# Will this change to a Trainium2 kernel pass its check?

The kernel runs 3 model parts in a row (pe, gru, lumina) on the 8 cores of one Trainium2 chip. It is written with Tile and Bass and kept as a source tree under src/, which a build step joins into one file. The check builds it, runs it in the instruction-level simulator with the race detector on, and compares the outputs with a reference. The source before the change passes.

## The change

~~~diff
--- a/src/common/consts.py
+++ b/src/common/consts.py
@@ -2,10 +2,7 @@
 import ml_dtypes
 from src.common.names import ALU, BF, F32, P
 ROWS = (
-    ("k_ident", 0, (P, P), BF, "start", "end"),
-    ("k_turn", 256, (P, P), BF, "start", "end"),
-    ("k_head", 512, (P, P), BF, "start", "end"),
-    ("k_ones", 768, (P, P), BF, "start", "end"),
+    ("k_mats", 0, (P, 4, P), BF, "start", "end"),
     ("k_minus", 1024, (P, P), F32, "start", "end"),
     ("k_neghalf", 3200, (P, 1), F32, "start", "end"),
     ("k_eps", 3232, (P, 4), F32, "start", "end"),
@@ -17,12 +14,13 @@
         turn[i + 1, i], turn[i, i + 1] = -1.0, 1.0
     head[:64, :64] = head[64:, 64:] = 1.0 / 64
     return np.concatenate([ident, turn, head, np.ones((P, P))], axis=1).astype(ml_dtypes.bfloat16)
+def name_matrices(sb):
+    sb.k_ident, sb.k_turn, sb.k_head, sb.k_ones = (sb.k_mats[:, i] for i in range(4))
 def load(k, batch):
     nc, sb = k.nc, k.sb
     packed = nc.inline_tensor(tables(), name="const_tables")
     minus = nc.inline_tensor((-np.eye(P)).astype(np.float32), name="const_minus")
-    for i, t in enumerate((sb.k_ident, sb.k_turn, sb.k_head, sb.k_ones)):
-        batch.load(nc.scalar, t[:, :], packed[:, i * P : (i + 1) * P])
+    batch.load(nc.scalar, sb.k_mats[:, :, :].rearrange("p a b -> p (a b)"), packed[:, :])
     batch.load(nc.scalar, sb.k_minus[:, :], minus[:, :])
     nc.gpsimd.memset(sb.k_neghalf[:, :], -0.5)
     for i, eps in enumerate(EPS_COLS):
--- a/src/common/norm.py
+++ b/src/common/norm.py
@@ -10,7 +10,8 @@
     k.act.after(k.pe, mark)
     m = k.act.mark(nc.scalar.activation(out=ln, in_=k.sb.bank(bank)[:, 0:n], func=ACT.Ln, scale=1.0 / width, bias=eps))
     k.act.after(k.act, m)
-    return k.act.mark(nc.scalar.activation(out=rstd, in_=ln, func=ACT.Exp, scale=-0.5))
+    m = k.act.mark(nc.scalar.activation(out=rstd, in_=ln, func=ACT.Exp, scale=-0.5))
+    return m
 def feature_norm(k, x, x_mark, parts, c, sq, ln, rstd, chunks, n, width, eps, banks, out, gain, bias, free=None):
     nc, sb = k.nc, k.sb
     total = sums(k, parts, banks[0], n)
--- a/src/common/rope.py
+++ b/src/common/rope.py
@@ -22,14 +22,15 @@
     cos = sin = done = turned = None
 def rotate(k, raw, raw_mark, n, cos, sin, bank, bank_free, t1, t2, before, outs, adder):
     nc, sb, r = k.nc, k.sb, Turn()
+    r.adder = adder
     ps = sb.bank(bank)[:, 0:n]
     for line in (k.pe, k.pool):
         line.after(*raw_mark)
     k.pe.after(*bank_free)
     r.turned = k.pe.mark(nc.tensor.matmul(ps, lhsT=sb.k_turn[:, :], rhs=raw, start=True, stop=True))
     if before:
-        k.pool.after(adder, before.done)
-        k.dve.after(adder, before.done)
+        k.pool.after(before.adder, before.done)
+        k.dve.after(before.adder, before.done)
     r.cos = k.pool.mark(nc.gpsimd.tensor_mul(t1, raw, cos))
     k.dve.after(k.pe, r.turned)
     r.sin = k.dve.mark(nc.vector.tensor_mul(t2, ps, sin))
--- a/src/common/vectors.py
+++ b/src/common/vectors.py
@@ -1,30 +1,29 @@
 from src.common.names import ALU, BF, F32, P
-EARLY = (("pe_g_a", 8), ("pe_b_a", 8), ("pe_b_q", 1), ("pe_b_k", 1))
-LATE = (
+LIST = (
     ("pe_b_o", 8), ("pe_ls_a", 8), ("pe_g_m", 8), ("pe_b_m", 8), ("pe_b_down", 8), ("pe_ls_m", 8), ("pe_b_up", 32),
     ("lumina_b_mod", 9), ("lumina_cond", 12),
 )
 HEADS = (("lumina_gq", "lumina_g_qn", "lumina_g_qn"), ("lumina_gk", "lumina_g_kn", "lumina_g_kn"), ("lumina_gqk", "lumina_g_qn", "lumina_g_kn"))
 COL, _n = {}, 0
-for _name, _rows in (*EARLY, *LATE):
+for _name, _rows in LIST:
     COL[_name] = (_n, _rows)
     _n += _rows
 for _name, _a, _b in HEADS:
     COL[_name] = (_n, 1)
     _n += 1
-N_EARLY, N_ALL = sum(n for _, n in EARLY), _n
+N_ALL = _n
 ROWS = (
-    ("v_early", 1536, (32, P), BF, "start", "qkv"),
-    ("v_late", 1792, (P, P), BF, "start", "att"),
+    ("v_rows", 1792, (P, P), BF, "start", "att"),
     ("v_cols", 2048, (P, P), F32, "start", "end"),
     ("v_bols", 2560, (P, 8), F32, "start", "end"),
     ("v_bdls", 2592, (P, 8), F32, "start", "end"),
     ("v_ba", 2624, (P, 8), BF, "start", "end"),
+    ("v_ga", 1536, (P, 8), BF, "start", "end"),
+    ("v_gaf", 1568, (P, 8), F32, "start", "end"),
     ("v_cqk", 2656, (P, 2), F32, "start", "end"),
-    ("v_bv", 2688, (1, P), BF, "start", "end"),
-    ("v_st", 2976, (P, 3, 2, 6), F32, "start", "end"),
-    ("v_mv", 3136, (P, 3, 2), F32, "start", "end"),
-    ("v_rs", 3168, (P, 3), F32, "start", "end"),
+    ("v_st", 1600, (P, 3, 2, 6), F32, "start", "end"),
+    ("v_mv", 1760, (P, 3, 2), F32, "start", "end"),
+    ("v_rs", 3840, (P, 3), F32, "start", "end"),
 )
 def col(k, name, i=0, count=1):
     at, rows = COL[name]
@@ -34,37 +33,28 @@
     flat = ap[:, :].flatten() if len(ap.shape) == 2 else ap[:]
     return flat.rearrange("(r p) -> r p", p=P)
 def load_early(k, batch):
-    at = 0
-    for name, n in EARLY:
-        batch.load(k.nc.sync, k.sb.v_early[at : at + n, :], rows_of(k.ins[name]))
-        at += n
-    batch.load(k.nc.sync, k.sb.v_bv[:, :], k.ins["pe_b_v"][:].rearrange("(r p) -> r p", r=1))
+    sb, ins, engine = k.sb, k.ins, k.nc.scalar
+    batch.load(engine, sb.v_ga[:, :], ins["pe_g_a"][:].rearrange("(p c) -> p c", c=8))
+    batch.load(engine, sb.v_ba[:, :], ins["pe_b_a"][:].rearrange("(p c) -> p c", c=8))
+    for i, name in enumerate(("pe_b_q", "pe_b_k", "pe_b_v")):
+        batch.load(engine, sb.v_bqkv[:, i], ins[name][:].rearrange("(r p) -> r p", r=1))
 def load_late(k, batch):
-    ins, engine = k.ins, k.nc.gpsimd
-    for name, n in LATE:
-        at = COL[name][0] - N_EARLY
-        batch.load(engine, k.sb.v_late[at : at + n, :], rows_of(ins[name]))
+    ins, engine = k.ins, k.nc.sync
+    for name, n in LIST:
+        batch.load(engine, k.sb.v_rows[COL[name][0] : COL[name][0] + n, :], rows_of(ins[name]))
     for name, a, b in HEADS:
-        at = COL[name][0] - N_EARLY
+        at = COL[name][0]
         for i, src in enumerate((a, b)):
-            batch.load(engine, k.sb.v_late[at : at + 1, 64 * i : 64 * i + 64], ins[src][:].rearrange("(r p) -> r p", r=1))
-def turn_early(k, batch, bank):
+            batch.load(engine, k.sb.v_rows[at : at + 1, 64 * i : 64 * i + 64], ins[src][:].rearrange("(r p) -> r p", r=1))
+def turn(k, batch, bank, free):
     nc, sb = k.nc, k.sb
-    ps = sb.bank_bf(bank)[:, 0:N_EARLY]
-    batch.done(k.pe)
-    m = k.pe.mark(nc.tensor.transpose(ps, sb.v_early[0:N_EARLY, :], sb.k_ident[0:N_EARLY, 0:N_EARLY]))
-    k.dve.after(k.pe, m)
-    nc.vector.tensor_copy(sb.v_ba[:, :], ps[:, 8:16])
-    return k.dve.mark(nc.vector.tensor_copy(sb.v_cols[:, 0:N_EARLY], ps))
-def turn_late(k, batch, bank, free):
-    nc, sb = k.nc, k.sb
-    n = N_ALL - N_EARLY
+    n = N_ALL
     ps = sb.bank_bf(bank)[:, 0:n]
     batch.done(k.pe)
     k.pe.after(*free)
-    m = k.pe.mark(nc.tensor.transpose(ps, sb.v_late[0:n, :], sb.k_ident[0:n, 0:n]))
+    m = k.pe.mark(nc.tensor.transpose(ps, sb.v_rows[0:n, :], sb.k_ident[0:n, 0:n]))
     k.dve.after(k.pe, m)
-    m = k.dve.mark(nc.vector.tensor_copy(sb.v_cols[:, N_EARLY:N_ALL], ps))
+    m = k.dve.mark(nc.vector.tensor_copy(sb.v_cols[:, 0:n], ps))
     k.dve.after(k.dve, m)
     nc.vector.tensor_mul(sb.v_bols[:, :], col(k, "pe_b_o", 0, 8), col(k, "pe_ls_a", 0, 8))
     return k.dve.mark(nc.vector.tensor_mul(sb.v_bdls[:, :], col(k, "pe_b_down", 0, 8), col(k, "pe_ls_m", 0, 8)))
--- a/src/main.py
+++ b/src/main.py
@@ -18,6 +18,7 @@
         self.stream, self.x = Stream(tc, self.sp), Exchange(tc, nc)
         self.up_done = {}
         self.sb = Arena(tc.nc, [*consts.ROWS, *vectors.ROWS, *pe_plan.ROWS, *gru_plan.ROWS, *lumina_plan.ROWS])
+        consts.name_matrices(self.sb)
 def input_shard_spec():
     by_column = (None, EIGHT)
     by_row = (EIGHT, None)
--- a/src/pe/attention.py
+++ b/src/pe/attention.py
@@ -12,9 +12,9 @@
     _, _, t0, n, _, _ = CHUNKS[j]
     tiles = n // P
     def unit(h, t, i):
-        q = sb.pe_qa[0:64, h, t0 + t * P : t0 + (t + 1) * P]
+        q = sb.pe_qa[:, h, t0 + t * P : t0 + (t + 1) * P]
         k0, width = PIECES[i]
-        softmax.max_unit(k, s.max_ring, q, sb.pe_ka[0:64, h], k0, width, sb.pe_m2[:, j % 2, h * 4 + t, i : i + 1])
+        softmax.max_unit(k, s.max_ring, q, sb.pe_ka[:, h], k0, width, sb.pe_m2[:, j % 2, h * 4 + t, i : i + 1])
     def finish():
         k.dve.after(*s.max_ring.read[s.max_ring.count - 1])
         for h in range(2):
@@ -34,7 +34,7 @@
             t, h = units[i]
             k.pe.after(k.act, s.rows[j, h])
             free = (k.pe, s.weighed.get((j - 1, t, h)))
-            scored[i] = softmax.score_unit(k, s.score_ring, sb.pe_qa[0:65, h, t0 : t0 + n], sb.pe_ka[0:65, h, t * P : (t + 1) * P], n, SCALE, probs[h][:, t, 0:n], free)
+            scored[i] = softmax.score_unit(k, s.score_ring, sb.pe_qa[:, h, t0 : t0 + n], sb.pe_ka[:, h, t * P : (t + 1) * P], n, SCALE, probs[h][:, t, 0:n], free)
         if beside:
             beside.pop(0)()
         if i >= 2:
@@ -56,10 +56,14 @@
         s.divided[j, h] = k.dve.mark(nc.vector.tensor_mul(sb.pe_mix[mine, :, own : own + each], src, rec))
     k.pool.after(k.dve, s.divided[j, 1])
     k.x.scatter(f"mix{j}", sb.pe_mixall[:, :, own : own + each], sb.pe_mix[:, :, own : own + each])
-def run(k, p, x_mark):
+def run(k, p):
     s = State()
-    k.pe.after(k.pool, p.turns[len(CHUNKS) - 1, 1].done)
-    k.pe.after(k.dve, x_mark)
+    last = len(CHUNKS) - 1
+    for i in range(len(CHUNKS)):
+        for which in range(2):
+            k.pe.after(p.turns[i, which].adder, p.turns[i, which].done)
+    k.pe.after(k.dve, p.values[last])
+    k.nc.scalar.preload_act_table_set("natural_log_exp_and_others")
     for unit in max_units(k, s, 0):
         unit()
     for j in range(len(CHUNKS)):
--- a/src/pe/first.py
+++ b/src/pe/first.py
@@ -1,39 +1,46 @@
-from src.common import rope, vectors
-from src.pe import load, norm, project
+from src.common import rope
+from src.pe import norm, project
 from src.pe.config import CHUNKS, TILES, columns
+LAST = {3: 0, 7: 1, 9: 2}
+def blank(k):
+    nc, sb = k.nc, k.sb
+    nc.vector.memset(sb.pe_va[:, :, 64:192], 1.0)
+    nc.vector.memset(sb.pe_qa[64:128, :, :], 0.0)
+    m = k.dve.mark(nc.vector.memset(sb.pe_ka[64:128, :, :], 0.0))
+    k.dve.after(k.dve, m)
+    return k.dve.mark(nc.vector.memset(sb.pe_ka[64:65, :, :], 1.0))
 def run(k, loads):
-    nc, sb = k.nc, k.sb
+    sb = k.sb
     n, p = norm.Norm(), project.Chunks()
-    nc.vector.memset(sb.pe_va[:, :, 64:192], 1.0)
-    ones = k.dve.mark(nc.vector.memset(sb.pe_ka[64:65, :, :], 1.0))
+    blank(k)
     loads.consts.done(k.pe)
-    cols = vectors.turn_early(k, loads.early, 0)
     norm.stats(k, n, 0, loads.x[0])
-    scaled, bias = project.fold(k, loads.qkv, cols)
     norm.rows(k, n, 0)
     norm.stats(k, n, 1, loads.x[1])
+    norm.rows(k, n, 1)
+    norm.scale(k, n, 0)
     norm.turn(k, n, 0, (0, 1))
-    norm.rows(k, n, 1)
-    loads.angles.done(k.pool)
-    jobs = [(sb.pe_angn[:, i, c[0] : c[0] + c[1]], columns(out, c)) for c in CHUNKS for i, out in enumerate((sb.pe_cosT, sb.pe_sinT))]
-    tables = rope.tables(k, jobs, sb.pe_angx, (4, 5))
+    scaled, bias = project.fold(k, loads.qkv, loads.early)
     marks = {}
-    for t in range(2, TILES + 3):
+    for t in range(2, TILES + 4):
         if t < TILES:
             norm.stats(k, n, t, loads.x[t])
+            norm.rows(k, n, t)
         if t - 1 < TILES:
+            norm.scale(k, n, t - 1)
             norm.turn(k, n, t - 1, (0, 1))
-        if t < TILES:
-            norm.rows(k, n, t)
-        if t - 3 in (3, 7, 9):
-            i = (3, 7, 9).index(t - 3)
-            project.turn(k, p, i, CHUNKS[i], tables)
+        if t == 3:
+            loads.angles.done(k.pool)
+            jobs = [(sb.pe_angn[:, i, c[0] : c[0] + c[1]], columns(out, c)) for c in CHUNKS for i, out in enumerate((sb.pe_cosT, sb.pe_sinT))]
+            tables = rope.tables(k, jobs, sb.pe_angx, (4, 5))
+        i = LAST.get(t - 3)
+        if i is not None:
+            project.turn(k, p, i, CHUNKS[i], tables, k.dve if i == 2 else k.pool)
             project.values(k, p, i, CHUNKS[i], marks[i][2], bias)
-        if t - 1 in (3, 7, 9):
-            i = (3, 7, 9).index(t - 1)
-            ready = [(k.act, n.copied[t - 1]), (k.dve, scaled)]
-            marks[i] = project.products(k, p, i, CHUNKS[i], ready)
+        i = LAST.get(t - 1)
+        if i is not None:
+            marks[i] = project.products(k, p, i, CHUNKS[i], [(k.act, n.copied[t - 1]), (k.dve, scaled)])
             project.raw(k, p, i, CHUNKS[i][3], marks[i])
-    k.norms, k.ones = n, ones
+    k.norms = n
     return p
 
--- a/src/pe/layer.py
+++ b/src/pe/layer.py
@@ -12,12 +12,12 @@
         self.x = [Batch(tc, f"x{t}") for t in range(TILES)]
 def start(k):
     loads = Loads(k)
-    vectors.load_early(k, loads.early)
     load.x_tiles(k, loads.x)
+    vectors.load_late(k, loads.late)
     consts.load(k, loads.consts)
     load.projection_weights(k, loads.qkv)
+    vectors.load_early(k, loads.early)
     load.angles(k, loads.angles)
-    vectors.load_late(k, loads.late)
     return loads
 def run(k):
     nc, sb = k.nc, k.sb
@@ -26,13 +26,14 @@
     for key, out, in_ in (*load.output_weights(k), *load.up_weights(k), *load.down_weights(k)[:5]):
         k.stream.push(key, out, in_)
     projected = first.run(k, loads)
-    k.sp.after(k.pool, projected.turns[2, 1].done)
+    for which in range(2):
+        k.sp.after(projected.turns[2, which].adder, projected.turns[2, which].done)
     load.own_rows(k, loads.own)
     for key, out, in_ in load.down_weights(k)[5:]:
-        k.stream.push(key, out, in_, [(k.pool, k.norms.rows[TILES - 1])])
-    late = vectors.turn_late(k, loads.late, 0, (k.act, k.norms.copied[8]))
-    x_mark = output.own_transposed(k, loads.own, (0, 1), ((k.dve, late), (k.act, k.norms.copied[9])))
-    s = attention.run(k, projected, x_mark)
+        k.stream.push(key, out, in_, [(k.dve, k.norms.rows[TILES - 1])])
+    s = attention.run(k, projected)
+    cols = vectors.turn(k, loads.late, 0, s.max_ring.read[s.max_ring.count - 2])
+    x_mark = output.own_transposed(k, loads.own, (2, 3), (s.max_ring.read[s.max_ring.count - 1],) * 2)
     h2 = output.run(k, x_mark, s)
     act, x2_mark = mlp.up(k, h2)
     gru_layer.prefetch(k)
--- a/src/pe/load.py
+++ b/src/pe/load.py
@@ -15,7 +15,7 @@
     batch.load(nc.sync, sb.pe_xo[0:32, 1], mine[0:1, 8:10].squeeze(0))
 def projection_weights(k, batch):
     for i, name in enumerate(("pe_w_q", "pe_w_k", "pe_w_v")):
-        batch.load(k.nc.scalar, k.sb.w_qkv[:, :, i * 128 : (i + 1) * 128], k.ins[name][:, :].rearrange("(k p) n -> p k n", p=128))
+        batch.load(k.nc.scalar, k.sb.w_qkv[:, i], k.ins[name][:, :].rearrange("(p k) n -> p k n", k=8))
 def output_weights(k):
     src = k.ins["pe_w_o"][:, :].rearrange("(k p) n -> p k n", p=128)
     return [(f"w_o{i}", k.sb.w_o[:, 4 * i : 4 * i + 4], src[:, 4 * i : 4 * i + 4]) for i in range(2)]
--- a/src/pe/norm.py
+++ b/src/pe/norm.py
@@ -3,12 +3,11 @@
 from src.pe.config import CHUNKS, EPS, KC
 class Norm:
     def __init__(self):
-        self.stats, self.rows, self.turned, self.copied = {}, {}, {}, {}
+        self.stats, self.roots, self.rows, self.turned, self.copied = {}, {}, {}, {}, {}
 def stats(k, s, t, x_batch):
     nc, sb, slot = k.nc, k.sb, t % 3
     x = sb.pe_x[:, t]
     x_batch.done(k.dve)
-    k.dve.after(k.pool, s.rows.get(t - 3))
     nc.vector.bn_stats(sb.v_st[:, slot, 0], x[:, 0:512])
     m = k.dve.mark(nc.vector.bn_stats(sb.v_st[:, slot, 1], x[:, 512:1024]))
     k.dve.after(k.dve, m)
@@ -18,18 +17,22 @@
     rs = sb.v_rs[:, slot : slot + 1]
     k.pool.after(k.dve, s.stats[t])
     k.pool.chain(nc.gpsimd.tensor_scalar_add(rs, sb.v_mv[:, slot, 1:2], EPS))
-    k.pool.chain(consts.inverse_root(k, rs, 1))
-    k.pool.after(k.pe, s.turned.get(t - 2))
-    s.rows[t] = k.pool.mark(
-        nc.gpsimd.tensor_scalar(out=sb.pe_hn[:, t % 2], in0=sb.pe_x[:, t], scalar1=sb.v_mv[:, slot, 0:1], scalar2=rs, op0=ALU.subtract, op1=ALU.mult)
+    s.roots[t] = k.pool.mark(consts.inverse_root(k, rs, 1))
+def scale(k, s, t):
+    nc, sb, slot = k.nc, k.sb, t % 3
+    k.dve.after(k.pool, s.roots[t])
+    k.dve.after(k.dve, s.stats[t])
+    k.dve.after(k.pe, s.turned.get(t - 2))
+    s.rows[t] = k.dve.mark(
+        nc.vector.tensor_scalar(out=sb.pe_hn[:, t % 2], in0=sb.pe_x[:, t], scalar1=sb.v_mv[:, slot, 0:1], scalar2=sb.v_rs[:, slot : slot + 1], op0=ALU.subtract, op1=ALU.mult)
     )
 def turn(k, s, t, banks):
     nc, sb, bank = k.nc, k.sb, banks[t % 2]
     ps = sb.bank_bf(bank).rearrange("p (k t) -> p k t", k=KC)
-    k.pe.after(k.pool, s.rows[t])
+    k.pe.after(k.dve, s.rows[t])
     k.pe.after(k.act, s.copied.get(t - 2))
     for c in range(KC):
-        inst = nc.tensor.transpose(ps[:, c], sb.pe_hn[:, t % 2, c * P : (c + 1) * P], sb.k_ident[:, :])
+        inst = nc.tensor.transpose(ps[:, c], sb.pe_hn[:, t % 2, c:1024:KC], sb.k_ident[:, :])
     s.turned[t] = k.pe.mark(inst)
     first, blocks, at, n, _, _ = CHUNKS[min(t // 4, 2)]
     dst = sb.pe_hT[:, :, at : at + n].rearrange("p k (c i b) -> p k i c b", c=8, i=blocks)[:, :, t - first]
--- a/src/pe/output.py
+++ b/src/pe/output.py
@@ -27,8 +27,7 @@
         k.x.arrived(k.pe, f"mix{j}")
     for i in range(2):
         k.stream.wait(k.pe, f"w_o{i}")
-    for line, mark in (attention.max_ring.read[u] for u in range(attention.max_ring.count - 2, attention.max_ring.count)):
-        k.pe.after(line, mark)
+    k.pe.after(k.dve, x_mark)
     read, parts = {}, []
     for m in range(KC):
         ps = sb.bank(BANKS[m % 4])[:, 0:OWN]
--- a/src/pe/plan.py
+++ b/src/pe/plan.py
@@ -3,7 +3,7 @@
 X_TILES = W_DN + 45056
 DN_HEAD = 20
 ROWS = (
-    ("w_qkv", W_QKV, (P, 8, 384), BF, "start", "qkv"),
+    ("w_qkv", W_QKV, (P, 3, 8, P), BF, "start", "qkv"),
     ("w_o", W_O, (P, 8, 1024), BF, "start", "wo"),
     ("w_up", W_UP, (P, 8, 8, 512), BF, "start", "up"),
     ("w_dn", W_DN, (P, DN_HEAD, 1024), BF, "start", "down"),
@@ -21,6 +21,7 @@
     ("pe_cosT", A0 + 44544, (P, 1280), BF, "start", "qkv"),
     ("pe_sinT", A0 + 47104, (P, 1280), BF, "start", "qkv"),
     ("pe_mixall", A0 + 49664, (P, 8, 160), BF, "start", "wo"),
+    ("v_bqkv", A0 + 53504, (1, 3, P), BF, "start", "qkv"),
     ("pe_angn", A0 + 52224, (P, 2, 10, 32), BF, "start", "qkv"),
     ("pe_angx", W_DN + 43008, (P, 8, 2, 32, 2), BF, "start", "qkv"),
     ("pe_PT0", A0, (P, 10, 512), BF, "att", "att"),
--- a/src/pe/project.py
+++ b/src/pe/project.py
@@ -1,28 +1,30 @@
-from src.common import rope, vectors
+from src.common import rope
 from src.common.names import ACT, ALU, P
 from src.pe.config import CHUNKS, KC
 BANK_Q, BANK_K, BANKS_TURN, BANKS_V = 2, 3, (4, 5), (6, 7)
-def fold(k, weights, cols):
+def fold(k, weights, early):
     nc, sb = k.nc, k.sb
     weights.done(k.pe)
-    k.pe.after(k.dve, cols)
+    early.done(k.pe)
     ps, pv = sb.bank(BANK_Q), sb.bank(BANK_K)[:, 0:P]
     for i in range(2):
         for c in range(KC):
-            inst = nc.tensor.matmul(ps[:, i : i + 1], lhsT=sb.w_qkv[:, c, i * P : (i + 1) * P], rhs=sb.v_ba[:, c : c + 1], start=(c == 0), stop=(c == KC - 1))
+            nc.tensor.matmul(ps[:, i : i + 1], lhsT=sb.w_qkv[:, i, c], rhs=sb.v_ba[:, c : c + 1], start=(c == 0), stop=False)
+        inst = nc.tensor.matmul(ps[:, i : i + 1], lhsT=sb.v_bqkv[:, i], rhs=sb.k_ones[0:1, 0:1], start=False, stop=True)
     qk = k.pe.mark(inst)
     for c in range(KC):
-        nc.tensor.matmul(pv, lhsT=sb.v_ba[:, c : c + 1].broadcast_to([P, P]), rhs=sb.w_qkv[:, c, 256:384], start=(c == 0), stop=False)
-    v = k.pe.mark(nc.tensor.matmul(pv, lhsT=sb.k_ones[0:1, :], rhs=sb.v_bv[:, :], start=False, stop=True))
+        nc.tensor.matmul(pv, lhsT=sb.v_ba[:, c : c + 1].broadcast_to([P, P]), rhs=sb.w_qkv[:, 2, c], start=(c == 0), stop=False)
+    v = k.pe.mark(nc.tensor.matmul(pv, lhsT=sb.k_ones[0:1, :], rhs=sb.v_bqkv[:, 2], start=False, stop=True))
+    early.done(k.dve)
+    gains = k.dve.mark(nc.vector.tensor_copy(sb.v_gaf[:, :], sb.v_ga[:, :]))
     k.dve.after(k.pe, qk)
-    at = vectors.COL["pe_b_q"][0]
-    nc.vector.tensor_add(sb.v_cqk[:, :], ps[:, 0:2], sb.v_cols[:, at : at + 2])
+    nc.vector.tensor_copy(sb.v_cqk[:, :], ps[:, 0:2])
     k.act.after(k.pe, v)
     bias = k.act.mark(nc.scalar.copy(sb.pe_cvb[:, :], pv))
     k.dve.after(k.pe, v)
-    k.dve.after(k.dve, cols)
+    k.dve.after(k.dve, gains)
     for c in range(KC):
-        inst = nc.vector.tensor_scalar_mul(sb.w_qkv[:, c], sb.w_qkv[:, c], vectors.col(k, "pe_g_a", c))
+        inst = nc.vector.tensor_scalar_mul(sb.w_qkv[:, :, c], sb.w_qkv[:, :, c], sb.v_gaf[:, c : c + 1])
     return k.dve.mark(inst), bias
 class Chunks:
     def __init__(self):
@@ -37,14 +39,14 @@
         ps = sb.bank(bank)[:, 0:n]
         k.pe.after(k.act, s.raw.get((i - 1, which)))
         for c in range(KC):
-            inst = nc.tensor.matmul(ps, lhsT=sb.w_qkv[:, c, which * P : (which + 1) * P], rhs=sb.pe_hT[:, c, t0 : t0 + n], start=(c == 0), stop=(c == KC - 1))
+            inst = nc.tensor.matmul(ps, lhsT=sb.w_qkv[:, which, c], rhs=sb.pe_hT[:, c, t0 : t0 + n], start=(c == 0), stop=(c == KC - 1))
         marks.append(k.pe.mark(inst))
     ps = sb.bank(BANKS_V[i % 2])[:, 0:n]
     k.pe.after(k.dve, s.values.get(i - 2))
     for t in range(n // P):
         for c in range(KC):
             at = t0 + t * P
-            inst = nc.tensor.matmul(ps[:, t * P : (t + 1) * P], lhsT=sb.pe_hT[:, c, at : at + P], rhs=sb.w_qkv[:, c, 256:384], start=(c == 0), stop=(c == KC - 1))
+            inst = nc.tensor.matmul(ps[:, t * P : (t + 1) * P], lhsT=sb.pe_hT[:, c, at : at + P], rhs=sb.w_qkv[:, 2, c], start=(c == 0), stop=(c == KC - 1))
     marks.append(k.pe.mark(inst))
     return marks
 def raw(k, s, i, n, marks):
@@ -56,7 +58,7 @@
         s.raw[i, which] = k.act.mark(
             k.nc.scalar.activation(out=k.sb.pe_qb[:, which, 0:n], in_=k.sb.bank(bank)[:, 0:n], func=ACT.Identity, bias=k.sb.v_cqk[:, which : which + 1], scale=1.0)
         )
-def turn(k, s, i, chunk, tables):
+def turn(k, s, i, chunk, tables, adder):
     sb = k.sb
     _, _, t0, n, _, _ = chunk
     cols = slice(t0, t0 + n)
@@ -67,7 +69,7 @@
         before = s.turns.get((i - 1, which))
         s.turns[i, which] = rope.rotate(
             k, sb.pe_qb[:, which, 0:n], (k.act, s.raw[i, which]), n, sb.pe_cosT[:, cols], sb.pe_sinT[:, cols], BANKS_TURN[which],
-            (k.dve, before.sin if before else None), sb.pe_t1[:, which, 0:n], sb.pe_t2[:, which, 0:n], before, outs, k.pool,
+            (k.dve, before.sin if before else None), sb.pe_t1[:, which, 0:n], sb.pe_t2[:, which, 0:n], before, outs, adder,
         )
 def values(k, s, i, chunk, mark, bias):
     nc, sb = k.nc, k.sb
--- a/src/schedule.py
+++ b/src/schedule.py
@@ -9,7 +9,6 @@
         y, (wide, narrow), small = pe.run(k)
         y0.send(k, 0, 128, sb.pe_y0n[:, 0], (k.act, wide))
         y0.send(k, 128, 32, sb.pe_y0n[0:32, 1], (k.dve, narrow))
-        k.x.departed(k.pool, k.x.sent)
     with k.tc.tile_critical(name="gru_lumina"):
         lumina.prefetch_late(k)
         beside = lumina.Beside(k)
~~~

## Review

The diff moves the vector transposition behind attention.run, gives own_transposed banks (2, 3) freed by a max_ring.read entry, and replaces output.run's tensor-line waits on two max_ring reads with one on x_mark. What do own_transposed and output.run in src/pe/output.py wait for, and which banks, tiles and column vectors do they touch?

~~~text
$ cat -n src/pe/output.py | sed -n '1,60p'
1	from src.common import norm, vectors
2	from src.common.names import ALU, P
3	from src.pe.config import EPS, KC, OWN, WIDTH
4	BANKS = (0, 1, 2, 3)
5	BANKS_NORM = (4, 5)
6	def own_transposed(k, batch, banks, free):
7	    nc, sb = k.nc, k.sb
8	    batch.done(k.pe)
9	    for half in range(2):
10	        ps = sb.bank_bf(banks[half])[:, 0 : 4 * OWN].rearrange("p (k t) -> p k t", k=4)
11	        k.pe.after(*free[half])
12	        for i in range(4):
13	            c = 4 * half + i
14	            nc.tensor.transpose(ps[:, i, 0:P], sb.pe_xo[:, 0, c * P : (c + 1) * P], sb.k_ident[:, :])
15	            inst = nc.tensor.transpose(ps[:, i, P:OWN], sb.pe_xo[0:32, 1, c * P : (c + 1) * P], sb.k_ident[0:32, 0:32])
16	        k.dve.after(k.pe, k.pe.mark(inst))
17	        mark = k.dve.mark(nc.vector.tensor_copy(sb.pe_xT[:, 4 * half : 4 * half + 4], ps))
18	    return mark
19	def run(k, x_mark, attention):
20	    nc, sb = k.nc, k.sb
21	    bias = sb.v_bols[:, :].unsqueeze(2).broadcast_to([P, KC, OWN])
22	    k.dve.after(k.dve, x_mark)
23	    for h in range(2):
24	        k.dve.after(k.pe, attention.weighed[2, 9, h])
25	    added = k.dve.mark(nc.vector.tensor_tensor(out=sb.pe_x2[:, :, :], in0=sb.pe_xT[:, :, :], in1=bias, op=ALU.add))
26	    for j in range(3):
27	        k.x.arrived(k.pe, f"mix{j}")
28	    for i in range(2):
29	        k.stream.wait(k.pe, f"w_o{i}")
30	    for line, mark in (attention.max_ring.read[u] for u in range(attention.max_ring.count - 2, attention.max_ring.count)):
31	        k.pe.after(line, mark)
32	    read, parts = {}, []
33	    for m in range(KC):
34	        ps = sb.bank(BANKS[m % 4])[:, 0:OWN]
35	        k.pe.after(k.dve, read.get(m - 4))
36	        for r in range(KC):
37	            inst = nc.tensor.matmul(ps, lhsT=sb.w_o[:, r, m * P : (m + 1) * P], rhs=sb.pe_mixall[:, r], start=(r == 0), stop=(r == KC - 1))
38	        k.dve.after(k.pe, k.pe.mark(inst))
39	        k.dve.after(k.dve, added)
40	        read[m] = k.dve.mark(
41	            nc.vector.scalar_tensor_tensor(out=sb.pe_x2[:, m], in0=ps, scalar=vectors.col(k, "pe_ls_a", m), in1=sb.pe_x2[:, m], op0=ALU.mult, op1=ALU.add)
42	        )
43	        k.act.after(k.dve, read[m])
44	        parts.append((sb.pe_x2b[:, m], k.act, k.act.mark(nc.scalar.copy(sb.pe_x2b[:, m], sb.pe_x2[:, m]))))
45	    k.wo_done = k.pe.n
46	    return norm.feature_norm(
47	        k, sb.pe_x2[:, :, :], read[KC - 1], parts, sb.pe_c[:, :, :], sb.pe_sq[:, :, :], sb.pe_rstd[:, 1], sb.pe_rstd[:, 0], KC, OWN, WIDTH,
48	        sb.k_eps[:, 0:1], BANKS_NORM, sb.pe_h2[:, :, :], lambda i: vectors.col(k, "pe_g_m", i), lambda i: vectors.col(k, "pe_b_m", i),
49	    )
~~~

Lines 6 to 18 show own_transposed waiting on the own-row batch and free[half], then copying on nc.vector; lines 22 to 31 show run taking x_mark on the vector line and max_ring reads on the tensor line. What is max_ring, which banks does it use, and what does attention.run order in src/pe/attention.py, the file of the diff hunk?

~~~text
$ cat -n src/pe/attention.py | sed -n '1,80p'
1	from src.common import softmax
2	from src.common.names import AXIS, P
3	from src.pe.config import CHUNKS, SCALE, TILES
4	PIECES = ((0, 640), (640, 640))
5	BANKS_MAX, BANKS_SCORE, BANKS_OUT = (0, 2), (4, 5), (6, 7)
6	class State:
7	    def __init__(self):
8	        self.max_ring, self.score_ring = softmax.Pass(BANKS_MAX), softmax.Pass(BANKS_SCORE)
9	        self.rows, self.max_done, self.weighed, self.divided = {}, {}, {}, {}
10	def max_units(k, s, j):
11	    sb, nc = k.sb, k.nc
12	    _, _, t0, n, _, _ = CHUNKS[j]
13	    tiles = n // P
14	    def unit(h, t, i):
15	        q = sb.pe_qa[0:64, h, t0 + t * P : t0 + (t + 1) * P]
16	        k0, width = PIECES[i]
17	        softmax.max_unit(k, s.max_ring, q, sb.pe_ka[0:64, h], k0, width, sb.pe_m2[:, j % 2, h * 4 + t, i : i + 1])
18	    def finish():
19	        k.dve.after(*s.max_ring.read[s.max_ring.count - 1])
20	        for h in range(2):
21	            m = sb.pe_m1[:, j % 2, 4 * h : 4 * h + tiles]
22	            mark = k.dve.mark(nc.vector.reduce_max(out=m, in_=sb.pe_m2[:, j % 2, 4 * h : 4 * h + tiles], axis=AXIS.X))
23	            s.rows[j, h] = softmax.max_rows(k, m, mark, tiles, s.max_ring, sb.pe_qa[64:65, h, t0 : t0 + n])
24	    units = [lambda h=h, t=t, i=i: unit(h, t, i) for h in range(2) for t in range(tiles) for i in range(2)]
25	    return units + [finish]
26	def weigh(k, s, j, beside):
27	    sb, nc = k.sb, k.nc
28	    _, _, t0, n, each, own = CHUNKS[j]
29	    probs = (sb.pe_PT0, sb.pe_PT1)
30	    units = [(t, h) for t in range(TILES) for h in range(2)]
31	    scored, beside = {}, list(beside)
32	    for i in range(len(units) + 2):
33	        if i < len(units):
34	            t, h = units[i]
35	            k.pe.after(k.act, s.rows[j, h])
36	            free = (k.pe, s.weighed.get((j - 1, t, h)))
37	            scored[i] = softmax.score_unit(k, s.score_ring, sb.pe_qa[0:65, h, t0 : t0 + n], sb.pe_ka[0:65, h, t * P : (t + 1) * P], n, SCALE, probs[h][:, t, 0:n], free)
38	        if beside:
39	            beside.pop(0)()
40	        if i >= 2:
41	            t, h = units[i - 2]
42	            if t == 0:
43	                k.pe.after(k.dve, s.divided.get((j - 1, h)))
44	            s.weighed[j, t, h] = softmax.value_unit(k, sb.bank(BANKS_OUT[h])[:, 0:n], sb.pe_va[:, t, h * P : h * P + P], probs[h][:, t, 0:n], scored[i - 2], t == 0, t == TILES - 1)
45	    for rest in beside:
46	        rest()
47	    last = TILES - 1
48	    outs = [(BANKS_OUT[h], s.weighed[j, last, h], h == 1) for h in range(2)]
49	    inverse = softmax.inverse_sums(k, outs, n, sb.pe_ln, sb.pe_rl, (k.dve, s.divided.get((j - 1, 1))))
50	    k.dve.after(k.act, inverse)
51	    for h in range(2):
52	        mine = slice(64 * h, 64 * h + 64)
53	        k.dve.after(k.pe, s.weighed[j, last, h])
54	        src = sb.bank(BANKS_OUT[h])[mine, 0:n].rearrange("p (c w) -> p c w", w=each)
55	        rec = sb.pe_rl[mine, 0:n].rearrange("p (c w) -> p c w", w=each)
56	        s.divided[j, h] = k.dve.mark(nc.vector.tensor_mul(sb.pe_mix[mine, :, own : own + each], src, rec))
57	    k.pool.after(k.dve, s.divided[j, 1])
58	    k.x.scatter(f"mix{j}", sb.pe_mixall[:, :, own : own + each], sb.pe_mix[:, :, own : own + each])
59	def run(k, p, x_mark):
60	    s = State()
61	    k.pe.after(k.pool, p.turns[len(CHUNKS) - 1, 1].done)
62	    k.pe.after(k.dve, x_mark)
63	    for unit in max_units(k, s, 0):
64	        unit()
65	    for j in range(len(CHUNKS)):
66	        weigh(k, s, j, max_units(k, s, j + 1) if j + 1 < len(CHUNKS) else ())
67	    return s
~~~

Line 5 gives max_ring banks (0, 2), line 23 passes the ring to softmax.max_rows, and the diff makes attention.run wait for the done marks of the turns of every chunk and for the last values mark. How does src/common/softmax.py advance the ring, what do its read entries hold, and which rows of pe_qa does max_rows write while 128-row operands are now read?

~~~text
$ cat -n src/common/softmax.py | sed -n '1,75p'
1	from src.common.names import ACT, AXIS, P
2	class Pass:
3	    def __init__(self, banks):
4	        self.banks, self.count, self.written, self.read = banks, 0, {}, {}
5	    def take(self, k):
6	        u = self.count
7	        self.count += 1
8	        if u >= len(self.banks):
9	            k.pe.after(*self.read[u - len(self.banks)])
10	        return u, self.banks[u % len(self.banks)]
11	def max_unit(k, ring, q, keys, k0, n, out):
12	    nc = k.nc
13	    u, bank = ring.take(k)
14	    ps = k.sb.bank(bank, 2)
15	    for at in range(0, n, 512):
16	        m = min(512, n - at)
17	        inst = nc.tensor.matmul(ps[:, at : at + m], lhsT=q, rhs=keys[:, k0 + at : k0 + at + m], start=True, stop=True)
18	    ring.written[u] = k.pe.mark(inst)
19	    k.dve.after(k.pe, ring.written[u])
20	    ring.read[u] = (k.dve, k.dve.mark(nc.vector.reduce_max(out=out, in_=ps[:, 0:n], axis=AXIS.X)))
21	def max_rows(k, m, mark, count, ring, q_row):
22	    nc = k.nc
23	    u, bank = ring.take(k)
24	    ps = k.sb.bank(bank)[64:65, 0 : count * P]
25	    k.pe.after(k.dve, mark)
26	    for i in range(count):
27	        inst = nc.tensor.matmul(ps[:, i * P : (i + 1) * P], lhsT=m[:, i : i + 1], rhs=k.sb.k_minus[:, :], start=True, stop=True)
28	    ring.written[u] = k.pe.mark(inst)
29	    k.act.after(k.pe, ring.written[u])
30	    ring.read[u] = (k.act, k.act.mark(nc.scalar.copy(q_row, ps)))
31	    return ring.read[u][1]
32	def score_unit(k, ring, q, keys, n, scale, probs, probs_free):
33	    nc = k.nc
34	    u, bank = ring.take(k)
35	    ps = k.sb.bank(bank)[:, 0:n]
36	    ring.written[u] = k.pe.mark(nc.tensor.matmul(ps, lhsT=keys, rhs=q, start=True, stop=True))
37	    k.act.after(k.pe, ring.written[u])
38	    k.act.after(*probs_free)
39	    ring.read[u] = (k.act, k.act.mark(nc.scalar.activation(out=probs, in_=ps, func=ACT.Exp, scale=scale)))
40	    return ring.read[u][1]
41	def value_unit(k, out, values, probs, probs_mark, first, last):
42	    k.pe.after(k.act, probs_mark)
43	    return k.pe.mark(k.nc.tensor.matmul(out, lhsT=values, rhs=probs, start=first, stop=last))
44	def inverse_sums(k, outs, n, lns, recips, free):
45	    nc, sb = k.nc, k.sb
46	    k.act.after(*free)
47	    for bank, mark, odd in outs:
48	        mine, sums = (slice(64, 128), slice(0, 64)) if odd else (slice(0, 64), slice(64, 128))
49	        k.act.after(k.pe, mark)
50	        inst = nc.scalar.activation(out=lns[mine, 0:n], in_=sb.bank(bank)[sums, 0:n], func=ACT.Ln)
51	    rows = slice(0, 128) if len(outs) == 2 else mine
52	    k.act.after(k.act, k.act.mark(inst))
53	    return k.act.mark(nc.scalar.activation(out=recips[rows, 0:n], in_=lns[rows, 0:n], func=ACT.Exp, scale=-1.0))
~~~

The ring takes alternate slots, and CHUNKS of 4, 4 and 2 tiles would end at entries 44 and 45, both read on nc.scalar, if those tile counts hold. The last score and value steps remain clear of banks 0 to 3. How does src/pe/plan.py place pe_qa, pe_ka, pe_xo, pe_xT and their neighbours, by byte and by life?

~~~text
$ cat -n src/pe/plan.py | sed -n '1,70p'
1	from src.common.names import BF, F32, P
2	W_QKV, W_O, W_UP, W_DN, A0 = 4096, 10240, 26624, 92160, 157696
3	X_TILES = W_DN + 45056
4	DN_HEAD = 20
5	ROWS = (
6	    ("w_qkv", W_QKV, (P, 8, 384), BF, "start", "qkv"),
7	    ("w_o", W_O, (P, 8, 1024), BF, "start", "wo"),
8	    ("w_up", W_UP, (P, 8, 8, 512), BF, "start", "up"),
9	    ("w_dn", W_DN, (P, DN_HEAD, 1024), BF, "start", "down"),
10	    ("w_dn_tail", W_DN + DN_HEAD * 2048, (P, 32 - DN_HEAD, 1024), BF, "att", "down"),
11	    ("pe_x", X_TILES, (P, 10, 1024), BF, "start", "qkv"),
12	    ("pe_hT", A0, (P, 8, 1280), BF, "start", "qkv"),
13	    ("pe_hn", A0 + 20480, (P, 2, 1024), BF, "start", "qkv"),
14	    ("pe_qb", A0 + 24576, (P, 2, 512), BF, "start", "qkv"),
15	    ("pe_t1", A0 + 26624, (P, 2, 512), BF, "start", "qkv"),
16	    ("pe_t2", W_DN + 40960, (P, 2, 512), BF, "start", "qkv"),
17	    ("pe_cvb", A0 + 28672, (P, P), F32, "start", "qkv"),
18	    ("pe_qa", A0 + 29184, (P, 2, 1280), BF, "start", "att"),
19	    ("pe_ka", A0 + 34304, (P, 2, 1280), BF, "start", "att"),
20	    ("pe_va", A0 + 39424, (P, 10, 256), BF, "start", "att"),
21	    ("pe_cosT", A0 + 44544, (P, 1280), BF, "start", "qkv"),
22	    ("pe_sinT", A0 + 47104, (P, 1280), BF, "start", "qkv"),
23	    ("pe_mixall", A0 + 49664, (P, 8, 160), BF, "start", "wo"),
24	    ("pe_angn", A0 + 52224, (P, 2, 10, 32), BF, "start", "qkv"),
25	    ("pe_angx", W_DN + 43008, (P, 8, 2, 32, 2), BF, "start", "qkv"),
26	    ("pe_PT0", A0, (P, 10, 512), BF, "att", "att"),
27	    ("pe_PT1", A0 + 10240, (P, 10, 512), BF, "att", "att"),
28	    ("pe_m2", A0 + 20480, (P, 2, 8, 2), F32, "att", "att"),
29	    ("pe_m1", A0 + 20608, (P, 2, 8), F32, "att", "att"),
30	    ("pe_ln", A0 + 20672, (P, 512), F32, "att", "att"),
31	    ("pe_rl", A0 + 22720, (P, 512), F32, "att", "att"),
32	    ("pe_mix", A0 + 24768, (P, 8, 160), BF, "att", "wo"),
33	    ("pe_xo", A0 + 44544, (P, 2, 1024), BF, "att", "att"),
34	    ("pe_xT", A0 + 52224, (P, 8, 160), BF, "att", "wo"),
35	    ("pe_x2", A0, (P, 8, 160), F32, "wo", "down"),
36	    ("pe_x2b", A0 + 5120, (P, 8, 160), BF, "wo", "wo"),
37	    ("pe_c", A0 + 7680, (P, 8, 160), F32, "wo", "wo"),
38	    ("pe_sq", A0 + 12800, (P, 8, 160), BF, "wo", "wo"),
39	    ("pe_h2", A0 + 15360, (P, 8, 160), BF, "wo", "up"),
40	    ("pe_rstd", A0 + 17920, (P, 2, 160), F32, "wo", "wo"),
41	    ("pe_hid", A0 + 29184, (P, 32, 160), BF, "up", "down"),
42	    ("pe_y0", A0 + 19200, (P, 8, 160), BF, "down", "gru_out"),
43	    ("pe_y0n", A0 + 21760, (P, 2, 1024), BF, "down", "gru"),
44	)
~~~

Plan lines 18 to 34 give pe_qa and pe_ka all P rows, pe_xo over cosT and sinT, and pe_xT over pe_angn (angn ends 52224+2*10*32*2=53504). The hazards to weigh are byte sharing at 1536 to 1784 and 3840; own-row and stream loads over rope tiles; the lost departed wait; stale names; and the preload call. Which lines name departed, preload, and removed attributes?

~~~text
$ grep -rnE 'departed|preload_act|k\.ones\b|turn_early|N_EARLY|v_bv|v_late|inverse_root|class (Line|Batch|Stream|Exchange|Arena)|\.scatter\(|\.send\(|def wait' src
src/pe/first.py:10:    cols = vectors.turn_early(k, loads.early, 0)
src/pe/first.py:37:    k.norms, k.ones = n, ones
src/pe/norm.py:21:    k.pool.chain(consts.inverse_root(k, rs, 1))
src/pe/mlp.py:57:        k.x.departed(line, k.x.sent)
src/pe/project.py:16:    v = k.pe.mark(nc.tensor.matmul(pv, lhsT=sb.k_ones[0:1, :], rhs=sb.v_bv[:, :], start=False, stop=True))
src/pe/attention.py:58:    k.x.scatter(f"mix{j}", sb.pe_mixall[:, :, own : own + each], sb.pe_mix[:, :, own : own + each])
src/schedule.py:10:        y0.send(k, 0, 128, sb.pe_y0n[:, 0], (k.act, wide))
src/schedule.py:11:        y0.send(k, 128, 32, sb.pe_y0n[0:32, 1], (k.dve, narrow))
src/schedule.py:12:        k.x.departed(k.pool, k.x.sent)
src/schedule.py:18:        y2.send(k, 0, 32, sb.l_yn[:, :], (k.act, rows))
src/schedule.py:19:        k.x.departed(k.pool, k.x.sent)
src/common/arena.py:16:class Arena:
src/common/lines.py:1:class Line:
src/common/lines.py:19:class Batch:
src/common/stream.py:2:class Stream:
src/common/stream.py:17:    def wait(self, line, key):
src/common/results.py:9:        k.x.send(key, self.buf[:, at : at + n, :], src, repeat="R p f -> S R p f")
src/common/consts.py:31:def inverse_root(k, x, n, rows=P):
src/common/vectors.py:15:N_EARLY, N_ALL = sum(n for _, n in EARLY), _n
src/common/vectors.py:18:    ("v_late", 1792, (P, P), BF, "start", "att"),
src/common/vectors.py:24:    ("v_bv", 2688, (1, P), BF, "start", "end"),
src/common/vectors.py:41:    batch.load(k.nc.sync, k.sb.v_bv[:, :], k.ins["pe_b_v"][:].rearrange("(r p) -> r p", r=1))
src/common/vectors.py:45:        at = COL[name][0] - N_EARLY
src/common/vectors.py:46:        batch.load(engine, k.sb.v_late[at : at + n, :], rows_of(ins[name]))
src/common/vectors.py:48:        at = COL[name][0] - N_EARLY
src/common/vectors.py:50:            batch.load(engine, k.sb.v_late[at : at + 1, 64 * i : 64 * i + 64], ins[src][:].rearrange("(r p) -> r p", r=1))
src/common/vectors.py:51:def turn_early(k, batch, bank):
src/common/vectors.py:53:    ps = sb.bank_bf(bank)[:, 0:N_EARLY]
src/common/vectors.py:55:    m = k.pe.mark(nc.tensor.transpose(ps, sb.v_early[0:N_EARLY, :], sb.k_ident[0:N_EARLY, 0:N_EARLY]))
src/common/vectors.py:58:    return k.dve.mark(nc.vector.tensor_copy(sb.v_cols[:, 0:N_EARLY], ps))
src/common/vectors.py:61:    n = N_ALL - N_EARLY
src/common/vectors.py:65:    m = k.pe.mark(nc.tensor.transpose(ps, sb.v_late[0:n, :], sb.k_ident[0:n, 0:n]))
src/common/vectors.py:67:    m = k.dve.mark(nc.vector.tensor_copy(sb.v_cols[:, N_EARLY:N_ALL], ps))
src/common/exchange.py:1:class Exchange:
src/common/exchange.py:15:        return self.send(key, dst, src, behind, repeat="R p f -> S p R f")
src/common/exchange.py:17:        return self.send(key, dst, src, behind, rearrange="R p S f -> S p R f")
src/common/exchange.py:23:    def departed(self, line, sent):
src/lumina/reduce.py:6:    k.x.departed(line, free)
src/lumina/reduce.py:11:    k.x.scatter(key, k.sb.l_recv[:, :, :], k.sb.l_send[:, :, :, :].rearrange("p s m t -> p s (m t)"), (k.pool, behind))
src/lumina/layer.py:15:            mod.send(self.k, self.mark)
(43 lines in all)
~~~

The grep lists departed at src/pe/mlp.py:57, src/schedule.py:12 and 19 and src/lumina/reduce.py:6, no preload use in src before the change, and k.ones set in first.py:37 alone. What does Exchange.send count and what does departed wait for, since the diff drops src/schedule.py:12?

~~~text
$ cat -n src/common/exchange.py | sed -n '1,45p'
1	class Exchange:
2	    def __init__(self, tc, nc):
3	        self.tc, self.nc = tc, nc
4	        self.left, self.sent = tc.alloc_semaphore("exchange_left"), 0
5	        self.came = {}
6	    def send(self, key, dst, src, behind=None, **pattern):
7	        if behind:
8	            self.arrived(*behind)
9	        sem = self.tc.alloc_semaphore(f"came_{key}")
10	        self.nc.gpsimd.remote_dma_broadcast_einops(dst, src, sem, self.left, **pattern)
11	        self.sent += self.nc.gpsimd.remote_dma_broadcast_local_sem_inc
12	        self.came[key] = (sem, 16)
13	        return self.sent
14	    def gather(self, key, dst, src, behind=None):
15	        return self.send(key, dst, src, behind, repeat="R p f -> S p R f")
16	    def scatter(self, key, dst, src, behind=None):
17	        return self.send(key, dst, src, behind, rearrange="R p S f -> S p R f")
18	    def arrived(self, line, key):
19	        sem, value = self.came[key]
20	        if line.seen.get(key, 0) < value:
21	            line.e.wait_ge(sem, value)
22	            line.seen[key] = value
23	    def departed(self, line, sent):
24	        if line.seen.get("left", 0) < sent:
25	            line.e.wait_ge(self.left, sent)
26	            line.seen["left"] = sent
~~~

Send adds a fixed amount to one counter, exchange_left, and departed waits for a running total, so the count does not tell one send from another. What does src/schedule.py, the file of the dropped line, send and wait for after line 12?

~~~text
$ cat -n src/schedule.py | sed -n '1,45p'
1	from src.common.results import Rows
2	from src.gru import layer as gru
3	from src.lumina import layer as lumina
4	from src.pe import layer as pe
5	def run(k):
6	    sb = k.sb
7	    y0, y1, y2 = Rows(k, "y0", 160, 1024), Rows(k, "y1", 96, 768), Rows(k, "y2", 32, 1536)
8	    with k.tc.tile_critical(name="pe"):
9	        y, (wide, narrow), small = pe.run(k)
10	        y0.send(k, 0, 128, sb.pe_y0n[:, 0], (k.act, wide))
11	        y0.send(k, 128, 32, sb.pe_y0n[0:32, 1], (k.dve, narrow))
12	        k.x.departed(k.pool, k.x.sent)
13	    with k.tc.tile_critical(name="gru_lumina"):
14	        lumina.prefetch_late(k)
15	        beside = lumina.Beside(k)
16	        g, late, early = gru.run(k, y, small, beside.calls())
17	        rows = lumina.run(k, g, late, early, y1)
18	        y2.send(k, 0, 32, sb.l_yn[:, :], (k.act, rows))
19	        k.x.departed(k.pool, k.x.sent)
20	        for out in (y0, y1, y2):
21	            out.arrived(k, k.sp)
22	    y0.store(k, k.outs[0], 10, 0)
23	    y1.store(k, k.outs[1], 6, 0)
24	    y2.store(k, k.outs[2], 2, 0)
~~~

Lines 10 to 19 show a departed wait of pool at line 12 between the two y0 sends and the next critical block, with line 19 the next departed in this file. Which placed tiles outside the pe and vector names, in plan lists anywhere in src, overlap pe_y0n at A0+21760, or the small addresses 1536 to 1784 and 3840 that the diff now uses?

~~~text
$ grep -rnE '^    \("([a-jlmnoq-u]\w*|k_(head|minus|neg|eps)\w*|k_[f-z]\w*)", .*\(.*"|^    \("\w+", [1-3][0-9][0-9][0-9], \(.*"(att|wo|up|down|gru)\w*", "|^ *[A-Z0-9_]+, .* = [0-9]+, [0-9]|^[A-Z0-9_]+ = [A-Z]\w* \+' src
src/pe/config.py:2:TOKENS, WIDTH, HIDDEN = 1280, 1024, 4096
src/pe/project.py:4:BANK_Q, BANK_K, BANKS_TURN, BANKS_V = 2, 3, (4, 5), (6, 7)
src/pe/plan.py:2:W_QKV, W_O, W_UP, W_DN, A0 = 4096, 10240, 26624, 92160, 157696
src/pe/plan.py:3:X_TILES = W_DN + 45056
src/gru/config.py:1:STEPS, SEQ, UNITS = 6, 16, 768
src/gru/config.py:2:GROUPS, EACH = 4, 192
src/gru/state.py:3:BANK_A, BANK_B = 5, 6
src/gru/plan.py:4:G0 = A0 + 29184 + 10240
src/gru/plan.py:6:    ("g_w_in", W0, (P, 6, 2304), BF, "down", "gru"),
src/gru/plan.py:7:    ("g_w_back", W0 + 27648, (P, 6, 2304), BF, "down", "gru"),
src/gru/plan.py:8:    ("g_w_o", W0 + 55296, (P, 6, 768), BF, "down", "gru_out"),
src/gru/plan.py:9:    ("g_h", G0, (P, 2, 192), F32, "down", "gru"),
src/gru/plan.py:10:    ("g_hb", G0 + 1536, (P, 192), BF, "down", "gru"),
src/gru/plan.py:11:    ("g_hT", G0 + 1920, (P, 6, 7, 32), BF, "down", "gru_out"),
src/gru/plan.py:12:    ("g_xT", G0 + 4608, (P, 6, 6, 32), BF, "down", "gru_out"),
src/gru/plan.py:13:    ("g_b_in", G0 + 6912, (1, 2304), BF, "down", "gru"),
src/gru/plan.py:14:    ("g_b_o", G0 + 11520, (1, 768), BF, "down", "gru_out"),
src/gru/plan.py:15:    ("g_r", A0 + 25856, (P, 192), F32, "gru", "gru"),
src/gru/plan.py:16:    ("g_z", A0 + 26624, (P, 192), F32, "gru", "gru"),
src/gru/plan.py:17:    ("g_omz", A0 + 27392, (P, 192), F32, "gru", "gru"),
src/gru/plan.py:18:    ("g_u", A0 + 28160, (P, 192), F32, "gru", "gru"),
src/gru/plan.py:19:    ("g_t", A0 + 28928, (P, 192), F32, "gru", "gru"),
src/gru/plan.py:20:    ("g_n", A0 + 29696, (P, 192), F32, "gru", "gru"),
src/gru/plan.py:21:    ("g_hC", A0 + 33536, (P, 6, 6, 16), BF, "gru", "gru_out"),
src/gru/plan.py:22:    ("g_y1", A0 + 30464, (P, 2, 768), BF, "gru", "l_in"),
src/common/arena.py:2:FIRST, END = 16512, 229344
src/common/consts.py:5:    ("k_ident", 0, (P, P), BF, "start", "end"),
src/common/consts.py:6:    ("k_turn", 256, (P, P), BF, "start", "end"),
src/common/consts.py:7:    ("k_head", 512, (P, P), BF, "start", "end"),
src/common/consts.py:8:    ("k_ones", 768, (P, P), BF, "start", "end"),
src/common/consts.py:9:    ("k_minus", 1024, (P, P), F32, "start", "end"),
src/common/consts.py:10:    ("k_neghalf", 3200, (P, 1), F32, "start", "end"),
src/common/consts.py:11:    ("k_eps", 3232, (P, 4), F32, "start", "end"),
src/common/vectors.py:5:    ("lumina_b_mod", 9), ("lumina_cond", 12),
src/lumina/config.py:2:TOKENS, WIDTH, HIDDEN = 256, 1536, 4096
src/lumina/config.py:4:HEADS, HEAD = 3, 64
src/lumina/plan.py:7:    ("l_w_qkv", W0, (P, 12, 576), BF, "down", "l_qkv"),
src/lumina/plan.py:8:    ("l_w_o", W0 + 13824, (P, 2, 1536), BF, "down", "l_wo"),
src/lumina/plan.py:9:    ("l_w_mod", W0 + 19968, (P, 12, 1152), BF, "gru", "gru"),
src/lumina/plan.py:10:    ("l_w_gate", W0 + 47616, (P, 12, 512), BF, "gru", "l_ff"),
(86 lines in all)
~~~

The grep placed gru tiles g_r at A0+25856 and up, directly after pe_y0n (21760+2*1024*2=25856), and showed no gru overlap there; its output stopped inside src/lumina/plan.py. Which lumina tiles are placed on A0+21760 to A0+25856 or on byte 3840, and from which phase?

~~~text
$ cat -n src/lumina/plan.py | sed -n '1,60p'
1	from src.common.names import BF, F32, P
2	from src.pe.plan import A0
3	W0 = 68608
4	V0 = 4096
5	L0, L1 = A0, A0 + 29184 + 18048
6	ROWS = (
7	    ("l_w_qkv", W0, (P, 12, 576), BF, "down", "l_qkv"),
8	    ("l_w_o", W0 + 13824, (P, 2, 1536), BF, "down", "l_wo"),
9	    ("l_w_mod", W0 + 19968, (P, 12, 1152), BF, "gru", "gru"),
10	    ("l_w_gate", W0 + 47616, (P, 12, 512), BF, "gru", "l_ff"),
11	    ("l_w_up", W0 + 59904, (P, 12, 512), BF, "gru", "l_ff"),
12	    ("l_w_down", W0 + 72192, (P, 4, 1536), BF, "gru", "l_down"),
13	    ("l_silu", 3264, (P, 12), BF, "start", "gru"),
14	    ("l_modown", 3296, (P, 9), F32, "start", "gru"),
15	    ("l_mod", 3360, (P, 8, 9), F32, "start", "end"),
16	    ("l_g1", 3648, (P, 12), F32, "start", "end"),
17	    ("l_g2", 3712, (P, 12), F32, "start", "end"),
18	    ("l_th", 3776, (P, 12), F32, "start", "gru"),
19	    ("l_n", L0, (P, 768), BF, "l_in", "l_in"),
20	    ("l_nT", L0 + 1536, (P, 6, 32), BF, "l_in", "l_in"),
21	    ("l_nall", L0 + 2304, (P, 8, 6, 32), BF, "gru_out", "l_in"),
22	    ("l_xT", L1, (P, 6, 32), BF, "l_in", "l_wo"),
23	    ("l_angn", L1 + 384, (P, 2, 2, 32), BF, "l_in", "l_in"),
24	    ("l_angx", L0 + 5376, (P, 8, 2, 32, 2), BF, "l_in", "l_in"),
25	    ("l_cosT", L1 + 640, (P, 256), BF, "l_in", "l_qkv"),
26	    ("l_sinT", L1 + 1152, (P, 256), BF, "l_in", "l_qkv"),
27	    ("l_recv", V0, (P, 8, 384), BF, "l_in", "l_down"),
28	    ("l_h2all", V0 + 6144, (P, 8, 12, 32), BF, "l_in", "l_ff"),
29	    ("l_hT", V0 + 12288, (P, 12, 256), BF, "l_in", "l_qkv"),
30	    ("l_sq", V0 + 18432, (P, 3, 256), BF, "l_qkv", "l_qkv"),
31	    ("l_rs", V0 + 19968, (P, 3, 256), F32, "l_qkv", "l_qkv"),
32	    ("l_ln", V0 + 23040, (P, 3, 256), F32, "l_qkv", "l_qkv"),
33	    ("l_qg", V0 + 26112, (P, 3, 256), BF, "l_qkv", "l_qkv"),
34	    ("l_t1", V0 + 27648, (P, 3, 256), BF, "l_qkv", "l_qkv"),
35	    ("l_t2", V0 + 29184, (P, 3, 256), BF, "l_qkv", "l_qkv"),
36	    ("l_qa", V0 + 30720, (P, 3, 256), BF, "l_in", "l_att"),
37	    ("l_ka", V0 + 32256, (P, 3, 256), BF, "l_in", "l_att"),
38	    ("l_va", V0 + 33792, (P, 2, 3, 128), BF, "l_in", "l_att"),
39	    ("l_PT", V0 + 35328, (P, 3, 2, 256), BF, "l_att", "l_att"),
40	    ("l_lnr", V0 + 38400, (P, 2, 256), F32, "l_att", "l_att"),
41	    ("l_rl", V0 + 40448, (P, 2, 256), F32, "l_att", "l_att"),
42	    ("l_m2", V0 + 42496, (P, 6), F32, "l_att", "l_att"),
43	    ("l_mix", V0 + 42528, (P, 2, 256), BF, "l_att", "l_wo"),
44	    ("l_send", V0 + 43552, (P, 8, 12, 32), BF, "l_wo", "l_down"),
45	    ("l_x2", V0 + 18432, (P, 12, 32), F32, "l_wo", "l_down"),
46	    ("l_x2b", V0 + 19968, (P, 12, 32), BF, "l_wo", "l_wo"),
47	    ("l_c", V0 + 20736, (P, 12, 32), F32, "l_wo", "l_wo"),
48	    ("l_sq2", V0 + 22272, (P, 12, 32), BF, "l_wo", "l_wo"),
49	    ("l_rstd", V0 + 23040, (P, 2, 32), F32, "l_wo", "l_wo"),
50	    ("l_h2", V0 + 23296, (P, 12, 32), BF, "l_wo", "l_wo"),
51	    ("l_hid", V0 + 24064, (P, 4, 256), BF, "l_ff", "l_down"),
52	    ("l_sg", V0 + 26112, (P, 2, 256), F32, "l_ff", "l_ff"),
53	    ("l_c2", V0 + 28160, (P, 12, 32), F32, "l_down", "l_down"),
54	    ("l_y", V0 + 29696, (P, 12, 32), BF, "l_down", "end"),
55	    ("l_yn", V0 + 30464, (32, 1536), BF, "l_down", "end"),
56	)
~~~

No lumina row meets A0+21760 to 25856 (the furthest from L0 ends at 5376+2048=7424), and l_th ends at 3776+48=3824 below v_rs at 3840, so both byte hazards close. What in src/pe/layer.py, whose hunk moves the transposition and own rows, still uses late, cols or the own-row order after attention, and when?

~~~text
$ cat -n src/pe/layer.py | sed -n '1,60p'
1	from src.common import consts, vectors
2	from src.common.lines import Batch
3	from src.gru import layer as gru_layer
4	from src.lumina import layer as lumina_layer
5	from src.pe import attention, first, load, mlp, output
6	from src.pe.config import TILES
7	class Loads:
8	    def __init__(self, k):
9	        tc = k.tc
10	        self.early, self.late, self.consts, self.qkv = (Batch(tc, n) for n in ("early", "late", "consts", "qkv"))
11	        self.angles, self.own = Batch(tc, "angles"), Batch(tc, "own")
12	        self.x = [Batch(tc, f"x{t}") for t in range(TILES)]
13	def start(k):
14	    loads = Loads(k)
15	    vectors.load_early(k, loads.early)
16	    load.x_tiles(k, loads.x)
17	    consts.load(k, loads.consts)
18	    load.projection_weights(k, loads.qkv)
19	    load.angles(k, loads.angles)
20	    vectors.load_late(k, loads.late)
21	    return loads
22	def run(k):
23	    nc, sb = k.nc, k.sb
24	    loads = start(k)
25	    loads.x[TILES - 1].done(k.sp)
26	    for key, out, in_ in (*load.output_weights(k), *load.up_weights(k), *load.down_weights(k)[:5]):
27	        k.stream.push(key, out, in_)
28	    projected = first.run(k, loads)
29	    k.sp.after(k.pool, projected.turns[2, 1].done)
30	    load.own_rows(k, loads.own)
31	    for key, out, in_ in load.down_weights(k)[5:]:
32	        k.stream.push(key, out, in_, [(k.pool, k.norms.rows[TILES - 1])])
33	    late = vectors.turn_late(k, loads.late, 0, (k.act, k.norms.copied[8]))
34	    x_mark = output.own_transposed(k, loads.own, (0, 1), ((k.dve, late), (k.act, k.norms.copied[9])))
35	    s = attention.run(k, projected, x_mark)
36	    h2 = output.run(k, x_mark, s)
37	    act, x2_mark = mlp.up(k, h2)
38	    gru_layer.prefetch(k)
39	    lumina_layer.prefetch_early(k)
40	    small = gru_layer.small_loads(k, [(k.pe, k.wo_done)])
41	    y = mlp.down(k, act, x2_mark)
42	    return y, mlp.rows(k, y), small
~~~

Lines 33 to 42 show late and x_mark feeding just own_transposed, attention.run and output.run there, mlp.down keeping x2_mark, so no stale name remains in layer.run. How do the rope adder lines order cos, sin and done when the adder is the vector line, and which totals do the other departed and sent lines pass?

~~~text
$ grep -rnE 'adder|r\.(done|sin|cos)|\.sent\b|departed\(|gather\(|reduce\.\w+\(|l_silu\[|def (after|mark|chain|done)|bank_free' src
src/pe/mlp.py:57:        k.x.departed(line, k.x.sent)
src/schedule.py:12:        k.x.departed(k.pool, k.x.sent)
src/schedule.py:19:        k.x.departed(k.pool, k.x.sent)
src/common/lines.py:7:    def mark(self, inst):
src/common/lines.py:11:    def chain(self, inst):
src/common/lines.py:15:    def after(self, line, value):
src/common/lines.py:26:    def done(self, line):
src/common/rope.py:23:def rotate(k, raw, raw_mark, n, cos, sin, bank, bank_free, t1, t2, before, outs, adder):
src/common/rope.py:28:    k.pe.after(*bank_free)
src/common/rope.py:31:        k.pool.after(adder, before.done)
src/common/rope.py:32:        k.dve.after(adder, before.done)
src/common/rope.py:33:    r.cos = k.pool.mark(nc.gpsimd.tensor_mul(t1, raw, cos))
src/common/rope.py:35:    r.sin = k.dve.mark(nc.vector.tensor_mul(t2, ps, sin))
src/common/rope.py:36:    adder.after(k.pool, r.cos)
src/common/rope.py:37:    adder.after(k.dve, r.sin)
src/common/rope.py:39:        inst = adder.e.tensor_tensor(out=dst, in0=t1[rows], in1=t2[rows], op=ALU.add)
src/common/rope.py:40:        r.done = k.pool.chain(inst) if adder is k.pool else k.dve.mark(inst)
src/common/exchange.py:4:        self.left, self.sent = tc.alloc_semaphore("exchange_left"), 0
src/common/exchange.py:11:        self.sent += self.nc.gpsimd.remote_dma_broadcast_local_sem_inc
src/common/exchange.py:13:        return self.sent
src/common/exchange.py:14:    def gather(self, key, dst, src, behind=None):
src/common/exchange.py:23:    def departed(self, line, sent):
src/lumina/reduce.py:6:    k.x.departed(line, free)
src/lumina/output.py:8:    spreads, bank_free = [], {}
src/lumina/output.py:20:        spreads.append(reduce.spread(k, m, ps, mark, 0))
src/lumina/output.py:21:    reduce.exchange(k, "att", spreads, "nall")
src/lumina/output.py:22:    att, mark = reduce.total(k, "att", BANK_SUM, [])
src/lumina/output.py:37:    k.x.gather("h2", sb.l_h2all[:, :, :, :].rearrange("p r c t -> p r (c t)"), sb.l_h2[:, :, :].rearrange("p c t -> p (c t)"), (k.pool, "att"))
src/lumina/layer.py:28:    return mlp.run(k, x2, sum_mark, k.x.sent)
src/lumina/mlp.py:38:        spreads.append(reduce.spread(k, m, ps, k.pe.mark(inst), sent))
src/lumina/mlp.py:39:    reduce.exchange(k, "ff", spreads, "h2")
src/lumina/mlp.py:40:    ff, mark = reduce.total(k, "ff", BANK_SUM, [])
src/lumina/mod.py:13:    return k.dve.mark(nc.vector.tensor_scalar_mul(sb.l_silu[:, :], sb.l_th[:, :], 0.5))
src/lumina/mod.py:22:            inst = nc.tensor.matmul(ps[:, j : j + 1], lhsT=sb.l_w_mod[:, c, j * P : (j + 1) * P], rhs=sb.l_silu[:, c : c + 1], start=(c == 0), stop=(c == KC - 1))
src/lumina/mod.py:28:    k.x.gather("mod", sb.l_mod[:, :, :], sb.l_modown[:, :])
src/lumina/enter.py:34:    k.x.gather("nall", sb.l_nall[:, :, :, :].rearrange("p r c t -> p r (c t)"), sb.l_nT[:, :, :].rearrange("p c t -> p (c t)"), (k.pool, "mod"))
~~~

Rope lines 36 to 40 make either adder wait for cos and sin, closing the dve case, and departed lines pass k.x.sent, except the opening 0 in src/lumina/output.py:20. The diff adds nc.scalar.preload_act_table_set to attention.run, absent from the src lines searched. Does the library define that method and the set name natural_log_exp_and_others?

~~~text
$ grep -rnE 'preload_act_table_set|natural_log_exp_and_others' lib/concourse
(library or docs, not printed)
~~~

The grep answered yes: the stub at bass_core_rust.pyi line 488 declares preload_act_table_set, and act_sets.py lines 205 and 530 carry the set name. What was opened shows no hazard that fires; Batch in src/common/lines.py, the arena, the stream and the end of tile_critical were not read and remain open at low weight. Does the check on the changed kernel agree?

## Verdict

1. The change regroups constants and weights, loads biases directly, scales rows on DVE, pads pe_qa and pe_ka to 128 rows, and transposes vectors and own rows after attention.
2. Heaviest risk, PSUM: before, attention.run waited for x_mark, and output.py 30-31 waited for two ring reads. With CHUNKS of 4, 4 and 2 tiles (a likely count), the ring ends at 18+18+10=46. Entry 44 (bank 0) and entry 45 (bank 2) are ACT reads; turn and own_transposed wait for them. softmax.py line 9 makes PE wait for entries 42 and 43, closing banks 1 and 3. x_mark follows those copies on DVE, so output.run's new wait covers banks 0 to 3.
3. Bytes: pe_angn ends at A0+53504, where v_bqkv begins; v_st ends at 1744, v_mv at 1784; l_th ends at 3824, below v_rs.
4. pe_xo overlaps cosT and sinT; SP now waits for both turns of the last chunk, whose adder is DVE, and rope.py 36-37 orders either adder after cos and sin.
5. Padding: blank zeroes rows 64 to 127 and sets key row 64 to one; query row 64 stays zero until max_rows writes it, after that chunk's max units.
6. Dropped departed: no printed gru or lumina row covers pe_y0n, and schedule.py 19 waits for the full total.
7. Open, low weight: Batch, Arena, Stream and tile_critical internals.

Forecast: passes.

## The check

~~~text
tile_stack_pe_gru_lumina.py: 41 modules, 1558 lines
Relative error of output 0 in the simulator: 2.944e-03
Relative error of output 1 in the simulator: 3.910e-03
Relative error of output 2 in the simulator: 4.378e-03
1 passed
~~~

## What the pass rests on

The check passed, so no hazard fired, and the printed result does not say why. The choice weighed first is output.run's new tensor-line wait on x_mark, which guards banks 0, 2 and 3 against the late vector copies. How do after, mark and done in src/common/lines.py, a file left unread before, set and skip waits?

~~~text
$ cat -n src/common/lines.py | sed -n '1,40p'
1	class Line:
2	    def __init__(self, tc, engine, name):
3	        self.e, self.name = engine, name
4	        self.sem = tc.alloc_semaphore(f"line_{name}")
5	        self.n = 0
6	        self.seen = {}
7	    def mark(self, inst):
8	        inst.then_inc(self.sem, 1)
9	        self.n += 1
10	        return self.n
11	    def chain(self, inst):
12	        value = self.mark(inst)
13	        self.after(self, value)
14	        return value
15	    def after(self, line, value):
16	        if value and self.seen.get(line.name, 0) < value:
17	            self.e.wait_ge(line.sem, value)
18	            self.seen[line.name] = value
19	class Batch:
20	    def __init__(self, tc, name):
21	        self.name, self.sem, self.n = name, tc.alloc_semaphore(f"batch_{name}"), 0
22	    def load(self, engine, out, in_):
23	        engine.dma_start(out=out, in_=in_).then_inc(self.sem, 16)
24	        self.n += 16
25	        return self
26	    def done(self, line):
27	        if line.seen.get(self.name, 0) < self.n:
28	            line.e.wait_ge(self.sem, self.n)
29	            line.seen[self.name] = self.n
~~~

The wait on x_mark in output.run, named in the diff hunk of src/pe/output.py, is weighed for removal, and the detector must see the loss without a bad timing. Which pages in docs describe how the race detector reports two accesses that are unordered?

~~~text
$ grep -rnE '[Rr]ace.?([Dd]etect|[Cc]ondition)|vector clock|happens.before' docs
(library or docs, not printed)
~~~

Lines 15 to 18 of src/common/lines.py show after skipping a falsy or already seen value and otherwise waiting on the count. The docs grep pointed to docs/trainium-docs/memories/02-psum.md line 206, where unordered accesses of two engines to one bank and quadrant are reported whatever their bytes. Does the check fail once output.run loses its tensor-line wait on x_mark?

The tensor-line wait on x_mark in output.run holds the projection matmuls back until DVE has copied the vectors out of bank 0 and the own rows out of banks 2 and 3. Without it, nothing read so far orders those copies before the matmuls for m=0, 2 and 3: the mix waits follow the earlier divisions, and read.get(m - 4) is empty until m=4. The race detector should report PE writing a bank that DVE still reads, most likely bank 0 first.

~~~diff
--- a/src/pe/output.py
+++ b/src/pe/output.py
@@ -27,7 +27,6 @@
         k.x.arrived(k.pe, f"mix{j}")
     for i in range(2):
         k.stream.wait(k.pe, f"w_o{i}")
-    k.pe.after(k.dve, x_mark)
     read, parts = {}, []
     for m in range(KC):
         ps = sb.bank(BANKS[m % 4])[:, 0:OWN]
~~~

The build should succeed and the run should stop in the race detector, as a data race or PSUM bank conflict between an output.run matmul at PE and a DVE copy in vectors.turn or own_transposed, likely on bank 0.

~~~text
tile_stack_pe_gru_lumina.py: 41 modules, 1557 lines
E   concourse.bass_interp.WorkerRaceCondition: Worker process crashed during simulation: 1 (exit code 1), 3 (exit code 1), 4 (exit code 1), 5 (exit code 1), 6 (exit code 1), 7 (exit code 1), 8 (exit code 1)
E   Worker 1 raised bass_rust.PsumBankConflict: PSUM bank conflict (core 0): PE WRITE(psum_banks) and the earlier DVE READ(psum_banks) both use PSUM bank 0, partitions 0-31, and nothing orders them: the earlier instruction is DVE instruction #123 and engine PE is only synchronized with DVE instructions through #122. Two engines may not access one 2048-byte PSUM bank within the same 32-partition quadrant at the same time, reads included and whether or not their bytes overlap (here partitions 0-127 on DVE and 0-127 on PE): the bank is one single-ported RAM per partition and the hardware does not arbitrate. On trn2 the NEFF runs to completion and NRT reports TRAINIUM_NC_ERROR_TYPE_PSUM_COLLISION (NRT_EXEC_COMPLETED_WITH_ERR, code 1004), a colliding read can return corrupted data and a colliding Activation or DVE write is mostly dropped; measured for every pairing of a PE write, an Activation read or write and a DVE read or write in one block, clean across quadrants and across banks. Order the two with a semaphore wait, or put them on different banks. (neuron-cc's scheduler fences such p
E   Prior Instruction I-1466 : DVE TensorCopy wait:S[line_pe]>=200 out=[dt.float32@timed_kernel/v_cols_106_set:[[128, 128], [1, 104]]] in=[dt.bfloat16@psum_banks_set:[[8192, 128], [1, 104]]]  update:S[line_dve]++1 layer=timed_kernel
E   Current Instruction I-1498 :  PE Matmult wait:S[stream_1]>=16 out=[dt.float32@psum_banks_set:[[4096, 128], [1, 160]]] in=[dt.bfloat16@timed_kernel/pe_mixall_133_set:[[1280, 128], [1, 160]], dt.bfloat16@timed_kernel/w_o_117_set:[[8192, 128], [1, 128]]] start_tensor_calc=True stop_tensor_calc=False tile_size=(128, 128) tile_position=(0, 0)  layer=timed_kernel
E   Prior READ AP: PhysicalAccessPattern(ap=[[8192, 128], [1, 104]], offset=0, dtype=dt.bfloat16, dynamic_ap_info=None, memref='psum_banks', memsetref='psum_banks_set', shape_register=None, bass_ap=None)
E   Current WRITE AP: PhysicalAccessPattern(ap=[[4096, 128], [1, 160]], offset=0, dtype=dt.float32, dynamic_ap_info=None, memref='psum_banks', memsetref='psum_banks_set', shape_register=None, bass_ap=None)
E   Prior Instruction Traceback:
E     File "test_sim_stack_pe_gru_lumina.py", line 1161, in test_tile_stack_pe_gru_lumina
E       _rtest()
E     File "test_sim_stack_pe_gru_lumina.py", line 867, in test_tile_stack_pe_gru_lumina
E       _ret = tile_stack_pe_gru_lumina_kernel(tc, ins, outs)
E     File "src/main.py:35, in tile_stack_pe_gru_lumina_kernel
E       schedule__run(k)
E     File "src/schedule.py:9, in schedule__run
E       y, (wide, narrow), small = pe_layer__run(k)
E     File "src/pe/layer.py:35, in pe_layer__run
E       cols = common_vectors__turn(k, loads.late, 0, s.max_ring.read[s.max_ring.count - 2])
E     File "src/common/vectors.py:57, in common_vectors__turn
E       m = k.dve.mark(nc.vector.tensor_copy(sb.v_cols[:, 0:n], ps))
E   Current Instruction Traceback:
E     File "test_sim_stack_pe_gru_lumina.py", line 1161, in test_tile_stack_pe_gru_lumina
E       _rtest()
E     File "test_sim_stack_pe_gru_lumina.py", line 867, in test_tile_stack_pe_gru_lumina
E       _ret = tile_stack_pe_gru_lumina_kernel(tc, ins, outs)
E     File "src/main.py:35, in tile_stack_pe_gru_lumina_kernel
E       schedule__run(k)
E     File "src/schedule.py:9, in schedule__run
E       y, (wide, narrow), small = pe_layer__run(k)
E     File "src/pe/layer.py:37, in pe_layer__run
E       h2 = pe_output__run(k, x_mark, s)
E     File "src/pe/output.py:35, in pe_output__run
E       inst = nc.tensor.matmul(ps, lhsT=sb.w_o[:, r, m * common_names__P : (m + 1) * common_names__P], rhs=sb.pe_mixall[:, r], start=(r == 0), stop=(r == pe_config__KC - 1))
E   (The other workers' errors are in this exception's `raised`, and on stderr.)
1 failed
~~~

## Why

The changed kernel passed. In src/pe/layer.py, vectors.turn and output.own_transposed are now called after attention.run and use PSUM banks 0, 2 and 3, which output.run reuses for its matmuls. DVE copies the vectors out of bank 0 before the own-row copies, the last of which sets x_mark; the wait of PE on x_mark in src/pe/output.py therefore covers them all. With just that wait removed, worker 1 raised PsumBankConflict on bank 0: PE was synchronized with DVE only through instruction #122, while the vector copy was #123. The run does not isolate banks 2 and 3, the ring waits, the byte layout or the dropped departed wait. Here, the versions that passed had PE wait for these DVE copies before output.run's matmuls reused their banks; the version without that wait failed.

Read before the verdict: src/pe/output.py:1-60, src/pe/attention.py:1-80, src/common/softmax.py:1-75, src/pe/plan.py:1-70, src/common/exchange.py:1-45, src/schedule.py:1-45, src/lumina/plan.py:1-60, src/pe/layer.py:1-60.
